# Will this change to a Trainium2 kernel pass its check?

The kernel runs 3 model parts in a row (bertl, olmo1, exaone) on the 8 cores of one Trainium2 chip. It is written with Tile and Bass and kept as a source tree under src/, which a build step joins into one file. The check builds it, runs it in the instruction-level simulator with the race detector on, and compares the outputs with a reference. The source before the change passes.

## The change

~~~diff
--- /dev/null
+++ b/src/common/first.py
@@ -0,0 +1,21 @@
+from concourse import mybir
+from concourse.replica_groups import get_cc_xor_peer_info
+from src.common.base import CORES
+def to_first(k, cc, i, recv, sends):
+    for arm in k.tc.SwitchCoreId([mybir.EngineType.Pool], n=128):
+        rank = arm.logical % CORES
+        if rank:
+            peer = get_cc_xor_peer_info(arm.logical, rank)
+            for dst, src in sends(rank):
+                cc.remote_dma(dst, src, remote_sem=cc.sems[i], pid=peer.peer_pid, routing_id=peer.peer_routing_id, dma_engine_mask=peer.peer_dma_mask)
+        else:
+            cc.wait_entry_barrier(synchronizes=[])
+            masks = [get_cc_xor_peer_info(arm.logical ^ r, r).peer_dma_mask for r in range(1, CORES)]
+            total = sum(mask.bit_count() * len(sends(r + 1)) for r, mask in enumerate(masks))
+            cc.wait_inc(cc.sems[i], total, acquire=[recv])
+class Stores:
+    def __init__(self, k):
+        self.k, self.pid = k, k.nc.sync.partition_id()
+    def put(self, out, src):
+        self.k.nc.sync.dma_start(out=out, in_=src, cond=self.pid == 0)
+
--- a/src/olmo1/plan.py
+++ b/src/olmo1/plan.py
@@ -31,6 +31,7 @@
             (f"o_ht{n}", (173 + i) * KB, (P, 512), BF, "o_out", "o_ffnA"),
             (f"o_hg{n}", (176 + 8 * i) * KB, (P, 8, 512), BF, "o_out", "o_ffnA" if n == "A" else "o_upB"),
             (f"o_st{n}", 205 * KB + 832 + 64 * i, (P, 12), F32, "o_out", "o_out"),
+            (f"o_all{n}", (51 + 8 * i) * KB, (P, 8, 512), BF, "e_out", "end"),
             (f"o_y1{n}", (164 + i) * KB, (P, 512), BF, "o_close" + n, "end"),
         ]
     for i in range(2):
--- a/src/schedule.py
+++ b/src/schedule.py
@@ -3,7 +3,8 @@
 from src.bertl.config import GROUPS
 from src.common import consts
 from src.common.base import BF
-from src.common.exchange import gather, gather_dram, meeting, scatter
+from src.common.exchange import gather, meeting, scatter
+from src.common.first import Stores, to_first
 from src.exaone import attend as e_attend, close as e_close, ffn as e_ffn, keys as e_keys, loads as e_loads, out as e_out
 from src.exaone import plan as e_plan, qkv as e_qkv
 from src.olmo1 import attend as o_attend, close as o_close, enter as o_enter, ffn as o_ffn, fold as o_fold, loads as o_loads, out as o_out
@@ -14,6 +15,7 @@
     for table in (consts.table("start", "end"), b_plan.table(), o_plan.table(), e_plan.table()):
         arena.place(table, LIFE)
 def run(k):
+    k.stores = Stores(k)
     bertl(k)
     olmo1(k)
     group_b(k)
@@ -59,10 +61,10 @@
     t = k.t
     o_loads.gate_up(k, gate=k.pe[0])
     o_qkv.run(k)
-    y0 = [k.nc.dram_tensor(f"y0{n}", [8, 128, w], BF) for n, w in (("A", 512), ("B", 256))]
-    with meeting(k, y0) as m:
+    y0 = {n: k.nc.dram_tensor(f"y0{n}", [8, 128, g.width], BF) for n, g in GROUPS}
+    with meeting(k, list(y0.values()), "first0") as m:
         for i, n in enumerate("AB"):
-            gather_dram(m, i, y0[i][:, :, :], t[f"b_y0{n}"][:])
+            to_first(k, m, i, y0[n][:, :, :], lambda r: [(y0[n][r, :, :], t[f"b_y0{n}"][:])])
     o_loads.gain(k)
     o_attend.run(k)
     with meeting(k, [t["o_got0"], t["o_got1"]]) as m:
@@ -77,22 +79,29 @@
     e_loads.attention(k)
     e_loads.past(k, "v")
     o_ffn.gate_up(k, "A", 0, 8)
-    for buf, first, i, w in ((y0[0], 256, 64, 512), (y0[1], 0, 32, 256)):
-        for q in range(1024 // w):
-            k.nc.sync.dma_start(out=k.outs[0][first : first + 8 * i, q * w : (q + 1) * w].rearrange("(r i) c -> r i c", i=i), in_=buf[:, q * i : (q + 1) * i, :])
+    for n, g in GROUPS:
+        store_y0(k, g, 256 if n == "A" else 0, t[f"b_y0{n}"], y0[n])
     with meeting(k, [t["o_yg0"], t["o_yg1"]]) as m:
         for c in range(2):
             o_ffn.down(k, "A", 8 * c, 8 * c + 8)
             scatter(m, c, t[f"o_yg{c}"][:], t[f"o_yp{c}"][:])
+def store_y0(k, g, at, own, others):
+    for q in range(g.parts):
+        part, col = slice(q * g.tok, (q + 1) * g.tok), slice(q * g.width, (q + 1) * g.width)
+        k.stores.put(k.outs[0][at : at + g.tok, col], own[part, :])
+        rest = k.outs[0][at + g.tok : at + 8 * g.tok, col].rearrange("(r i) c -> r i c", i=g.tok)
+        k.stores.put(rest, others[1:8, part, :])
 def send_rows(k, n):
-    y1 = k.nc.dram_tensor(f"y1{n}", [8, 128, 512], BF)
-    with meeting(k, [y1]) as m:
-        gather_dram(m, 0, y1[:, :, :], k.t[f"o_y1{n}"][:])
-    return y1
-def store_rows(k, n, y1):
+    t = k.t
+    with meeting(k, [t[f"o_all{n}"]], "first" + n) as m:
+        to_first(k, m, 0, t[f"o_all{n}"][:], lambda r: [(t[f"o_all{n}"][:, r, :], t[f"o_y1{n}"][:])])
+def store_rows(k, n):
+    t = k.t
     for q in range(4):
-        dst = k.outs[1][:, q * 512 : q * 512 + 512].rearrange("(r n i) c -> n r i c", n=2, i=32)
-        k.nc.sync.dma_start(out=dst["AB".index(n)], in_=y1[:, q * 32 : q * 32 + 32, :])
+        part = slice(32 * q, 32 * q + 32)
+        dst = k.outs[1][:, q * 512 : q * 512 + 512].rearrange("(r n i) c -> n i r c", n=2, i=32)["AB".index(n)]
+        k.stores.put(dst[:, 0, :], t[f"o_y1{n}"][part, :])
+        k.stores.put(dst[:, 1:8, :], t[f"o_all{n}"][part, 1:8, :])
 def group_b(k):
     t = k.t
     e_loads.small(k)
@@ -134,13 +143,13 @@
     with meeting(k, [t["o_yg1"]]) as m:
         o_ffn.down(k, "B", 14, 16)
         scatter(m, 0, t["o_yg1"][:], t["o_yp1"][:])
-    y1a = send_rows(k, "A")
+    send_rows(k, "A")
     e_out.total(k, "m", "e_parts1")
     e_out.add_norm(k, "m", 32)
     o_close.run(k, "B")
-    y1b = send_rows(k, "B")
+    send_rows(k, "B")
     e_close.run(k)
-    store_rows(k, "A", y1a)
-    k.nc.sync.dma_start(out=k.outs[2][:, :], in_=t["e_row"][:].rearrange("i h p c -> i (h p c)"))
-    store_rows(k, "B", y1b)
+    store_rows(k, "A")
+    k.stores.put(k.outs[2][:, :], t["e_row"][:].rearrange("i h p c -> i (h p c)"))
+    store_rows(k, "B")
 
~~~

## Review

The diff sends the rows to core 0 with a new to_first in place of gather_dram and adds tiles o_allA and o_allB. First question: what stands in src/schedule.py between send_rows, store_rows and the end of the kernel, and which meetings are opened there?

~~~text
$ cat -n src/schedule.py | sed -n '81,150p'
81	        for q in range(1024 // w):
82	            k.nc.sync.dma_start(out=k.outs[0][first : first + 8 * i, q * w : (q + 1) * w].rearrange("(r i) c -> r i c", i=i), in_=buf[:, q * i : (q + 1) * i, :])
83	    with meeting(k, [t["o_yg0"], t["o_yg1"]]) as m:
84	        for c in range(2):
85	            o_ffn.down(k, "A", 8 * c, 8 * c + 8)
86	            scatter(m, c, t[f"o_yg{c}"][:], t[f"o_yp{c}"][:])
87	def send_rows(k, n):
88	    y1 = k.nc.dram_tensor(f"y1{n}", [8, 128, 512], BF)
89	    with meeting(k, [y1]) as m:
90	        gather_dram(m, 0, y1[:, :, :], k.t[f"o_y1{n}"][:])
91	    return y1
92	def store_rows(k, n, y1):
93	    for q in range(4):
94	        dst = k.outs[1][:, q * 512 : q * 512 + 512].rearrange("(r n i) c -> n r i c", n=2, i=32)
95	        k.nc.sync.dma_start(out=dst["AB".index(n)], in_=y1[:, q * 32 : q * 32 + 32, :])
96	def group_b(k):
97	    t = k.t
98	    e_loads.small(k)
99	    o_ffn.gate_up(k, "B", 0, 1)
100	    o_close.run(k, "A")
101	    with meeting(k, [t["e_xg"]], "e") as m:
102	        e_qkv.enter(k)
103	        gather(m, 0, t["e_xg"][:], t["e_xs"][:])
104	    o_ffn.gate_up(k, "B", 1, 3)
105	    e_qkv.run(k)
106	    o_ffn.gate_up(k, "B", 3, 4)
107	    e_attend.turn(k)
108	    o_ffn.gate_up(k, "B", 4, 5)
109	    e_attend.scores(k)
110	    e_loads.tiles(k, "e_wg", "exaone_w_gate")
111	    o_ffn.gate_up(k, "B", 5, 6)
112	    e_attend.flip(k)
113	    o_ffn.gate_up(k, "B", 6, 7)
114	    e_attend.mix(k)
115	    e_loads.tiles(k, "e_wu", "exaone_w_up")
116	    o_ffn.gate_up(k, "B", 7, 8)
117	    e_loads.tiles(k, "e_wd", "exaone_w_down")
118	    with meeting(k, [t["e_parts0"]], "e") as m:
119	        e_out.partial(k, "a", "e_wo", 2, "e_mT")
120	        gather(m, 0, t["e_parts0"][:], t["e_part"][:])
121	    with meeting(k, [t["o_yg0"]]) as m:
122	        o_ffn.down(k, "B", 0, 4)
123	        o_ffn.down(k, "B", 4, 8)
124	        scatter(m, 0, t["o_yg0"][:], t["o_yp0"][:])
125	    e_out.total(k, "a", "e_parts0")
126	    o_ffn.down(k, "B", 8, 10)
127	    e_out.add_norm(k, "a", 16)
128	    o_ffn.down(k, "B", 10, 12)
129	    e_ffn.run(k)
130	    o_ffn.down(k, "B", 12, 14)
131	    with meeting(k, [t["e_parts1"]], "e") as m:
132	        e_out.partial(k, "m", "e_wd", 4, "e_hid")
133	        gather(m, 0, t["e_parts1"][:], t["e_part"][:])
134	    with meeting(k, [t["o_yg1"]]) as m:
135	        o_ffn.down(k, "B", 14, 16)
136	        scatter(m, 0, t["o_yg1"][:], t["o_yp1"][:])
137	    y1a = send_rows(k, "A")
138	    e_out.total(k, "m", "e_parts1")
139	    e_out.add_norm(k, "m", 32)
140	    o_close.run(k, "B")
141	    y1b = send_rows(k, "B")
142	    e_close.run(k)
143	    store_rows(k, "A", y1a)
144	    k.nc.sync.dma_start(out=k.outs[2][:, :], in_=t["e_row"][:].rearrange("i h p c -> i (h p c)"))
145	    store_rows(k, "B", y1b)
~~~

src/schedule.py lines 83 to 145 show the meetings in order; streams other than the default are named "e". Hazards to examine: o_all bytes at 51 to 67 KB, b_y0 life until store_y0, the core-0 count, new streams, and conditional stores. First: when do b_y0A and b_y0B die?

~~~text
$ cat -n src/bertl/plan.py | sed -n '1,80p'
1	from src.bertl.config import GROUPS, ROWS
2	from src.common.arena import KB
3	from src.common.base import BF, F32, P
4	def table():
5	    rows = [(f"b_x{i}", (99 + 2 * i) * KB, (P, 1024), BF, "start", "b_flip") for i in range(6)]
6	    rows += [(f"b_xt{b}", (111 + 6 * b) * KB, (P, 8, 384), BF, "b_flip", "b_attend") for b in range(2)]
7	    rows += [(f"b_w{n}", (123 + 2 * i) * KB, (P, 8, P), BF, "start", "b_attend") for i, n in enumerate("qkv")]
8	    for b in range(2):
9	        rows += [(f"b_{n}t{b}", 129 * KB + 768 * (2 * i + b), (P, 384), BF, "b_qkv", "b_attend") for i, n in enumerate("qk")]
10	        rows += [(f"b_v{b}", 132 * KB + 768 * b, (P, 3, P), BF, "b_qkv", "b_attend")]
11	        rows += [(f"b_pT{b}", 136 * KB + 512 + 4608 * b, (P, 2, 3, 384), BF, "b_attend", "b_attend")]
12	    rows += [("b_p", 133 * KB + 512, (P, 4, 384), BF, "b_attend", "b_attend"), ("b_sm", 145 * KB + 512, (P, 4, 4), F32, "b_attend", "b_attend")]
13	    rows += [(f"b_wo{i}", (147 + 4 * i) * KB, (P, 2, 1024), BF, "start", "b_out") for i in range(4)]
14	    for i, (n, _) in enumerate(ROWS):
15	        rows += [(f"b_{n}A", (183 + i) * KB, (P, 512), BF, "start", "b_close"), (f"b_{n}B", 189 * KB + 512 * i, (P, 256), BF, "start", "b_close")]
16	    rows += [(f"b_b{n}", 192 * KB + 32 * i, (P, 4 if n == "up" else 1), F32, "start", "b_down") for i, n in enumerate(("q", "k", "up"))]
17	    rows += [("b_bv", 192 * KB + 256, (P, P), BF, "start", "b_attend")]
18	    rows += [("b_mix", 199 * KB + 512, (P, 8, 96), BF, "b_attend", "b_out"), ("b_got", 201 * KB, (P, 8, 96), BF, "b_attend", "b_out")]
19	    rows += [("b_wup", 35 * KB, (P, 8, 512), BF, "start", "b_down"), ("b_wdn", 43 * KB, (P, 4, 1024), BF, "start", "b_down")]
20	    for n, g in GROUPS:
21	        a = n == "A"
22	        size = g.width * 2
23	        rows += [
24	            (f"b_z{n}", (195 if a else 197) * KB, (P, g.width), F32, "b_out", "b_close"),
25	            (f"b_xo{n}", (198 if a else 199) * KB, (P, g.width), BF, "start", "b_out"),
26	            (f"b_xg{n}", (51 if a else 59) * KB, (P, 8, g.width), BF, "b_out", "b_down"),
27	            (f"b_hid{n}", (63 if a else 67) * KB, (P, 4, 8 * g.tok), BF, "b_up", "b_down"),
28	            (f"b_x1{n}", 93 * KB + (0 if a else 1024), (P, g.width), BF, "b_out", "b_close"),
29	            (f"b_x1t{n}", 94 * KB + (512 if a else 1536), (P, g.width), BF, "b_out", "b_up"),
30	            (f"b_st{n}", 98 * KB + (0 if a else 64), (P, 12), F32, "b_out", "b_close"),
31	            (f"b_y0{n}", 204 * KB + (0 if a else 1024), (P, g.width), BF, "b_close", "o_out"),
32	        ]
33	    rows += [(f"b_yp{i}", (69 + 4 * i) * KB, (P, 8, 256), BF, "b_down", "b_close") for i in range(3)]
34	    rows += [(f"b_yg{i}", (81 + 4 * i) * KB, (P, 8, 256), BF, "b_down", "b_close") for i in range(3)]
35	    return rows
~~~

Question for this part: which olmo1 tiles lie at 51 to 67 KB?

~~~text
$ cat -n src/olmo1/plan.py | sed -n '1,80p'
1	from src.common.arena import KB
2	from src.common.base import BF, F32, P
3	def wo_life(i):
4	    return "b_qkv" if i < 3 else "b_out" if i < 12 else "b_up"
5	def table():
6	    rows = [(f"o_raw{n}", at * KB, (P, 16, 256), BF, "start", "b_up") for n, at in zip("qkv", (19, 27, 85))]
7	    rows += [("o_wf", 163 * KB, (P, 8, 768), BF, "b_out", "o_qkv"), ("o_fold", 175 * KB, (P, 4, 256), F32, "b_out", "b_up")]
8	    rows += [(f"o_cs{i}", (179 + i) * KB, (P, 4, P), BF, "start", "b_flip") for i in range(2)]
9	    rows += [("vecs", 181 * KB, (48, P), BF, "start", "b_flip"), ("cols", 205 * KB + 512, (P, 48), F32, "b_flip", "end")]
10	    rows += [("o_cst", 193 * KB, (P, 2, 512), BF, "b_flip", "o_qkv")]
11	    rows += [("o_n0", 96 * KB, (P, 512), BF, "b_close", "o_enter"), ("o_nt", 97 * KB, (P, 512), BF, "b_close", "o_enter")]
12	    rows += [("o_ng", 175 * KB, (P, 8, 512), BF, "o_enter", "o_qkv")]
13	    rows += [("o_rope", 183 * KB, (P, 4, 512), BF, "o_qkv", "o_qkv")]
14	    rows += [(f"o_{n}{h}", (187 + 2 * h + i) * KB, (P, 512), BF, "o_qkv", "o_attend") for h in range(2) for i, n in enumerate("qk")]
15	    rows += [("o_v", 191 * KB, (P, 4, 256), BF, "o_qkv", "o_attend")]
16	    rows += [("o_p", 183 * KB, (P, 4, 512), BF, "o_attend", "o_attend"), ("o_pT", 195 * KB, (P, 3, 512), BF, "o_attend", "o_attend")]
17	    rows += [(f"o_mix{h}", (198 + h) * KB, (P, 8, 64), BF, "o_attend", "o_out") for h in range(2)]
18	    rows += [(f"o_got{h}", (200 + h) * KB, (P, 8, 64), BF, "o_attend", "o_out") for h in range(2)]
19	    rows += [("o_sm", 205 * KB + 704, (P, 4, 4), F32, "o_attend", "o_attend"), ("o_st0", 205 * KB + 768, (P, 12), F32, "b_close", "o_enter")]
20	    rows += [(f"o_wo{i}", (99 + 4 * i) * KB, (P, 2048), BF, wo_life(i), "o_out") for i in range(16)]
21	    rows += [(f"o_wg{i}", (35 + 4 * i) * KB, (P, 2, 1024), BF, "o_qkv", "o_upB") for i in range(8)]
22	    rows += [(f"o_wu{i}", (67 + 4 * i) * KB, (P, 2, 1024), BF, "o_qkv", "o_upB") for i in range(8)]
23	    rows += [(f"o_wd{j}", (99 + 4 * j) * KB, (P, 2048), BF, "o_ffnA", "o_downB") for j in range(8)]
24	    rows += [("o_gm", 175 * KB, (P, 512), BF, "o_attend", "o_out"), ("o_hid", 131 * KB, (P, 8, 256), BF, "o_ffnA", "o_downB")]
25	    rows += [("o_sg", 163 * KB, (P, 2, 256), BF, "o_ffnA", "o_upB")]
26	    for i, n in enumerate("AB"):
27	        rows += [
28	            (f"o_yd{n}", (202 + i) * KB, (P, 512), BF, "o_enter", "o_out"),
29	            (f"o_x1{n}", (167 + 2 * i) * KB, (P, 512), F32, "o_out", "o_close" + n),
30	            (f"o_h2{n}", (171 + i) * KB, (P, 512), BF, "o_out", "o_out"),
31	            (f"o_ht{n}", (173 + i) * KB, (P, 512), BF, "o_out", "o_ffnA"),
32	            (f"o_hg{n}", (176 + 8 * i) * KB, (P, 8, 512), BF, "o_out", "o_ffnA" if n == "A" else "o_upB"),
33	            (f"o_st{n}", 205 * KB + 832 + 64 * i, (P, 12), F32, "o_out", "o_out"),
34	            (f"o_y1{n}", (164 + i) * KB, (P, 512), BF, "o_close" + n, "end"),
35	        ]
36	    for i in range(2):
37	        rows += [(f"o_yp{i}", (135 + 4 * i) * KB, (P, 8, 256), BF, "o_ffnA", "o_closeB"), (f"o_yg{i}", (143 + 4 * i) * KB, (P, 8, 256), BF, "o_ffnA", "o_closeB")]
38	    return rows
~~~

Question for this part: which exaone tiles lie at 51 to 67 KB from phase e_out to end?

~~~text
$ cat -n src/exaone/plan.py | sed -n '1,80p'
1	from src.common.arena import KB
2	from src.common.base import BF, F32, P
3	def table():
4	    rows = [(f"e_kp{i}", (69 + 4 * i) * KB, (P, 4, 8, 64), BF, "start", "e_keys") for i in range(4)]
5	    rows += [(f"e_kT{i}", (3 + 4 * i) * KB, (P, 4, 512), BF, "e_keys", "e_attend") for i in range(4)]
6	    rows += [(f"e_vp{i}", (19 + 4 * i) * KB, (P, 4, 8, 64), BF, "b_down", "e_mix") for i in range(4)]
7	    rows += [("e_w", 151 * KB, (P, 16, 384), BF, "o_ffnA", "e_qkv"), ("e_wo", 192 * KB, (P, 2, 2048), BF, "o_ffnA", "e_out")]
8	    rows += [("e_wg", 3 * KB, (P, 16, 512), BF, "e_flip", "e_ffn"), ("e_wu", 19 * KB, (P, 16, 512), BF, "o_upB", "e_ffn")]
9	    rows += [("e_wd", 35 * KB, (P, 4, 2048), BF, "e_out", "e_close"), ("e_row", 67 * KB, (16, 2, P, 8), BF, "e_close", "e_close")]
10	    rows += [("e_xs", 166 * KB, (P, 256), BF, "o_closeA", "e_qkv"), ("e_xg", 176 * KB, (P, 8, 256), BF, "o_closeA", "e_qkv")]
11	    rows += [("e_gqk", 171 * KB, (16, 5, 64), BF, "o_closeA", "e_qkv"), ("e_cs", 171 * KB + 640, (16, 2, 32), BF, "o_closeA", "e_qkv")]
12	    rows += [("e_q", 180 * KB, (16, 5, 64), F32, "e_qkv", "e_qkv"), ("e_sq", 181 * KB + 256, (16, 5, 64), F32, "e_qkv", "e_qkv")]
13	    rows += [("e_qd", 182 * KB + 512, (16, 5, 2, 64), BF, "e_qkv", "e_attend"), ("e_rs", 166 * KB + 512, (16, 8), F32, "e_qkv", "e_qkv")]
14	    rows += [("e_vn", 166 * KB + 544, (16, 64), BF, "e_qkv", "e_mix"), ("e_qT", 205 * KB, (P, 5, 16), BF, "e_attend", "e_attend")]
15	    rows += [("e_qb", 200 * KB, (P, 16, 16, 4), BF, "e_attend", "e_attend"), ("e_p", 202 * KB, (64, 2, 4, P), BF, "e_attend", "e_flip")]
16	    rows += [("e_pT", 204 * KB, (P, 8, 64), BF, "e_flip", "e_mix"), ("e_sm", 166 * KB + 672, (64, 8), F32, "e_attend", "e_attend")]
17	    rows += [("e_pnm", 166 * KB + 704, (64, 16), BF, "e_attend", "e_flip"), ("e_pn", 166 * KB + 736, (16, 64), BF, "e_flip", "e_mix")]
18	    rows += [("e_mT", 166 * KB + 864, (P, 2, 16), BF, "e_mix", "e_out")]
19	    rows += [("e_x1", 172 * KB, (P, 256), F32, "e_qkv", "e_close"), ("e_x1h", 173 * KB, (P, 256), BF, "e_norm", "e_close")]
20	    rows += [("e_part", 173 * KB + 512, (P, 256), BF, "e_out", "e_close"), ("e_sq2", 174 * KB, (P, 256), F32, "e_out", "e_close")]
21	    rows += [("e_t", 175 * KB, (P, 256), F32, "e_out", "e_close"), ("e_ss", 205 * KB + 160, (P, 2, 16), F32, "e_out", "e_close")]
22	    rows += [("e_parts0", 176 * KB, (P, 8, 256), BF, "e_out", "e_norm"), ("e_parts1", 180 * KB, (P, 8, 256), BF, "e_ffn", "e_close")]
23	    rows += [("e_sg", 171 * KB + 768, (P, 4, 16), BF, "e_ffn", "e_ffn"), ("e_hid", 171 * KB + 896, (P, 4, 16), BF, "e_ffn", "e_ffn")]
24	    return rows
~~~

The plans put o_wg4 to o_wg7 at 51 to 67 KB until o_upB, e_wd at 35 to 51 KB and e_row at 67 KB; b_y0A and b_y0B end at o_out, and e_pT lies at 204 KB from e_flip. Question: where does the library define the collective, its barrier, its waits, its peer information and its core switch?

~~~text
$ grep -rnE 'def (collective|wait_entry_barrier|wait_inc|remote_dma\w*|get_cc_xor_peer_info|SwitchCoreId|partition_id)\b|class \w*Collective\w*' lib/concourse
(library or docs, not printed)
~~~

The grep pointed to lib/concourse/tile.py line 2266 for the collective. What do a named stream and the semaphores of a collective mean there?

~~~text
$ cat -n lib/concourse/tile.py | sed -n '2266,2345p'
(library or docs, not printed)
~~~

The grep pointed to lib/concourse/replica_groups.py line 551. Question for this part: does the peer mask depend on the sender or only on the XOR distance?

~~~text
$ cat -n lib/concourse/replica_groups.py | sed -n '540,619p'
(library or docs, not printed)
~~~

get_cc_xor_peer_info takes the mask from sender and peer, so the core-0 sum over sender arm.logical ^ r matches each sender. The lines did not show how the ready signal orders earlier readers. Question: what does the rest of _collective_alloc state of it?

~~~text
$ cat -n lib/concourse/tile.py | sed -n '2345,2424p'
(library or docs, not printed)
~~~

The grep pointed to lib/concourse/tile.py line 2623. Question for this part: what does the join of SwitchCoreId pad?

~~~text
$ cat -n lib/concourse/tile.py | sed -n '2600,2679p'
(library or docs, not printed)
~~~

Question: where do the docs describe conditional stores, the core that is compared, core switches, streams, and limits on them?

~~~text
$ grep -rnE 'cond=|SwitchCoreId|stream=|partition_id|core 0|every core|each core'"'"'s out|wait_entry_barrier|neighbou?rs' docs
(library or docs, not printed)
~~~

SwitchCoreId pads slots at its join. The next page to read is docs/trainium-docs/programming-models/02-tile.md, up to line 182, on bytes reused by memory that is not a tile. Question: is the write of peers into o_all, over o_wg4 to o_wg7, ordered behind a section that read them?

~~~text
$ cat -n docs/trainium-docs/programming-models/02-tile.md | sed -n '150,182p'
(library or docs, not printed)
~~~

Question for this part: which count does the end of a section in src/olmo1/ffn.py list for o_wg4 to o_wg7?

~~~text
$ cat -n src/olmo1/ffn.py | sed -n '1,80p'
1	from src.common.base import ACT, ALU, P
2	from src.common.order import end
3	def gate_up(k, name, lo, hi):
4	    nc, t = k.nc, k.t
5	    gated, upped = k.pe[0], k.pe[1]
6	    acted, done = k.ac[0], k.ve[0]
7	    hg, hid, sg = t[f"o_hg{name}"], t["o_hid"], t["o_sg"]
8	    with k.section(f"o_up{name}{lo}") as ends:
9	        for i, j in enumerate(range(lo, hi)):
10	            pair = k.bank[2 * (j % 2)], k.bank[2 * (j % 2) + 1]
11	            for bank, n, count, free in ((pair[0], "g", gated, acted), (pair[1], "u", upped, done)):
12	                if i >= 2:
13	                    nc.tensor.wait_ge(free.sem, i - 1)
14	                for kt in range(16):
15	                    q, b = divmod(kt, 4)
16	                    at = b * P + q * 32
17	                    ins = nc.tensor.matmul(bank[:, 0:256], t[f"o_w{n}{kt // 2}"][:, kt % 2, j * P : (j + 1) * P], hg[:, :, at : at + 32], start=kt == 0, stop=kt == 15)
18	                count.up(ins)
19	            nc.scalar.wait_ge(gated.sem, i + 1)
20	            if i >= 2:
21	                nc.scalar.wait_ge(done.sem, i - 1)
22	            acted.up(nc.scalar.activation(sg[:, j % 2, :], pair[0][:, 0:256], ACT.Silu))
23	            nc.vector.wait_ge(upped.sem, i + 1)
24	            nc.vector.wait_ge(acted.sem, i + 1)
25	            done.up(nc.vector.tensor_tensor(hid[:, j, :], pair[1][:, 0:256], sg[:, j % 2, :], ALU.mult))
26	        end(ends, upped, hg, *(t[f"o_w{n}{i}"] for n in "gu" for i in range(8)))
27	        used = {j % 2 for j in range(lo, hi)}
28	        end(ends, acted, *(k.bank[2 * u] for u in used))
29	        end(ends, done, hid, sg, *(k.bank[2 * u + 1] for u in used))
30	def down(k, name, lo, hi):
31	    nc, t = k.nc, k.t
32	    made, by_ve, by_ac = k.pe[2], k.ve[1], k.ac[1]
33	    hid, out = t["o_hid"], t[f"o_yp{lo // 8}"]
34	    to = out[:].rearrange("p s (b c) -> p s b c", c=32)
35	    with k.section(f"o_down{name}{lo}") as ends:
36	        for i, c in enumerate(range(lo, hi)):
37	            bank = k.bank[i % 4]
38	            if i >= 4:
39	                nc.tensor.wait_ge(*((by_ve if i % 2 else by_ac).sem, (i - 4) // 2 + 1))
40	            for j in range(8):
41	                ins = nc.tensor.matmul(bank[:, 0:256], t[f"o_wd{j}"][:, c * P : (c + 1) * P], hid[:, j, :], start=j == 0, stop=j == 7)
42	            made.up(ins)
43	            src = bank[:, 0:256].rearrange("p (s c) -> p s c", s=8)
44	            if i % 2:
45	                nc.vector.wait_ge(made.sem, i + 1)
46	                by_ve.up(nc.vector.tensor_copy(to[:, :, c % 8, :], src))
47	            else:
48	                nc.scalar.wait_ge(made.sem, i + 1)
49	                by_ac.up(nc.scalar.copy(to[:, :, c % 8, :], src))
50	        end(ends, made, hid, *(t[f"o_wd{j}"] for j in range(8)))
51	        n = min(hi - lo, 4)
52	        end(ends, by_ve, out, *(k.bank[i] for i in range(1, n, 2)))
53	        end(ends, by_ac, out, *(k.bank[i] for i in range(0, n, 2)))
~~~

src/olmo1/ffn.py line 26 lists the eight o_wg tiles at the count upped in each gate_up section, and the doc page says that, outside a section's body and at its edges, Tile orders accesses to tensors that alloc_sbuf_tensor_at placed on shared bytes under different names, so that its item on reused bytes does not apply between them. What remains open is the skipped sync stores, which cores the check compares and the limit on barrier semaphores. Question: does the changed kernel pass?

## Verdict

1. The gather_dram exchanges of three meetings become sends to core 0, in streams first0, firstA and firstB; core 0 alone stores the outputs.
2. Bytes: o_allA and o_allB lie at 51 to 67 KB from e_out. o_wg4 to o_wg7 end at o_upB, e_wd covers 35 to 51 KB, e_row starts at 67 KB. ffn.py line 26 lists o_wg at upped; Outside section bodies and at their edges, Tile orders aliases that alloc_sbuf_tensor_at placed under different names, and the ready signal carries the shared APs, so the peers' writes likely follow the matmuls.
3. Late reads: b_y0A and b_y0B are now read by sync stores beyond their planned o_out. Their next users in the plans, e_pT at 204 KB and e_qT at 205 KB, are written in group_b, after the stores in order; alias tracking likely holds them back.
4. Count: senders 1 to 7 and the core-0 sum use the same sender, peer and mask function, with one send each. The join of SwitchCoreId brings the slot on the other cores to the same total.
5. Barriers: bodies no longer tie all cores, but each new stream is opened once, so no second signal can reach its barrier. Core 0 waits for the entry itself.
6. Layout: the row formulas give the same rows; slot 0 is not read.
7. Open: skipped sync stores, the compared cores, the semaphore limit. These weigh most, yet likely hold.

Forecast: passes.

## The check

~~~text
tile_stack_bertl_olmo1_exaone.py: 38 modules, 1478 lines
Relative error of output 0 in the simulator: 4.859e-03
Relative error of output 1 in the simulator: 7.566e-03
Relative error of output 2 in the simulator: 1.094e-02
1 passed
~~~

## What the pass rests on

The check passed, with relative errors from 4.859e-03 to 1.094e-02 on the three outputs, so the answer to the last question is yes. The choice falls on the acquire list in to_first in src/common/first.py. Question: without it, does the check report a race or a bad read in the buffers that core 0 stores from?

In to_first of src/common/first.py, core 0 announces the arrivals with wait_inc and acquire=[recv]. That list makes its later stores from y0A, y0B, o_allA and o_allB wait for the seven peers' sends. With an empty list the count is still announced, but no dependency names the buffer, so the sync stores in store_y0 and store_rows can read before the rows land. The store of group B likely comes soonest after its sends. The kernel should fail in the run, by a race or by a read of bytes that the peers have not written.

~~~diff
--- a/src/common/first.py
+++ b/src/common/first.py
@@ -12,7 +12,7 @@
             cc.wait_entry_barrier(synchronizes=[])
             masks = [get_cc_xor_peer_info(arm.logical ^ r, r).peer_dma_mask for r in range(1, CORES)]
             total = sum(mask.bit_count() * len(sends(r + 1)) for r, mask in enumerate(masks))
-            cc.wait_inc(cc.sems[i], total, acquire=[recv])
+            cc.wait_inc(cc.sems[i], total, acquire=[])
 class Stores:
     def __init__(self, k):
         self.k, self.pid = k, k.nc.sync.partition_id()
~~~

The build likely succeeds and the run fails on core 0, worker 1: a RaceCondition between a peer's send and a sync store, or a bad read of y0A, o_allA or o_allB.

~~~text
tile_stack_bertl_olmo1_exaone.py: 38 modules, 1478 lines
src/main.py:22: in tile_stack_bertl_olmo1_exaone_kernel
src/schedule.py:20: in schedule__run
src/schedule.py:67: in schedule__olmo1
src/common/first.py:15: in common_first__to_first
E   AssertionError: wait_inc needs a buffer in acquire= or acquire_for_writing=, or must execute (block_collective=True): otherwise nothing waits for the increment
1 failed
~~~

## Why

In to_first of src/common/first.py, core 0's wait_inc does not execute, so the call has to name a buffer whose later accesses can wait. With acquire=[recv] the check passed; with acquire=[], the only difference, the build stopped at line 15, and the message says that otherwise nothing waits for the increment. The runs do not isolate the order of the stores behind the sends, nor the new streams or the bytes at 51 to 67 KB.

The try slipped where it held that an empty list still announces the count and lets the stores read early: the call itself was refused, and no race or bad read was shown.

In these runs, the kernel passed with the receive buffer named in each wait_inc that does not execute, and was refused at the build when to_first named none.

Read before the verdict: src/schedule.py:81-150, src/bertl/plan.py:1-80, src/olmo1/plan.py:1-80, src/exaone/plan.py:1-80, lib/concourse/tile.py:2266-2345, lib/concourse/replica_groups.py:540-619, lib/concourse/tile.py:2345-2424, lib/concourse/tile.py:2600-2679, docs/trainium-docs/programming-models/02-tile.md:150-182, src/olmo1/ffn.py:1-80.
